# Will this change to a Trainium2 kernel pass its check?

The kernel runs 3 model parts in a row (loftr, citri, dsdec) on the 8 cores of one Trainium2 chip. It is written with Tile and Bass and kept as a source tree under src/, which a build step joins into one file. The check builds it, runs it in the instruction-level simulator with the race detector on, and compares the outputs with a reference. The source before the change passes.

## The change

~~~diff
--- a/src/citri/down.py
+++ b/src/citri/down.py
@@ -25,7 +25,6 @@
         if o == 0:
             stream.wait(nc.tensor, k, WDOWN)
             nc.tensor.wait_ge(k.small.bdown, 16)
-            nc.tensor.wait_ge(k.act, act)
             for i in range(8):
                 nc.tensor.matmul(out[i], a.brow[:, i // 4, i % 4 * 128:i % 4 * 128 + 128], a.pat[:], start=i == 0, stop=False, skip_group_check=True)
         elif o > 1:
--- a/src/citri/norm.py
+++ b/src/citri/norm.py
@@ -7,21 +7,19 @@
         engine.wait_ge(k.pe, pe - 2 + i)
         for src, b, c, m in conv.parts(a, i):
             copy(a.ub[:, b, c], src).then_inc(sem, 1)
-    n = u = n._replace(act=n.act + 4, dve=n.dve + 2)
-    n = fill(0, n)
-    nc.tensor.wait_ge(k.act, u.act)
-    nc.tensor.wait_ge(k.dve, u.dve)
-    n = norms.mean(k, n, a.ones10[:], 2, 128, [a.ub[:, b, :] for b in range(8)], a.mu2[:])
-    n = fill(1, n)
+    n = n._replace(act=n.act + 4, dve=n.dve + 2)
+    nc.tensor.wait_ge(k.act, n.act)
+    nc.tensor.wait_ge(k.dve, n.dve)
+    n = m = norms.mean(k, n, a.ones10[:], 2, 128, [a.ub[:, b, :] for b in range(8)], a.mu2[:])
+    n = fill(1, fill(0, n))
     spans = (slice(0, 3), slice(3, 6), slice(6, 8))
-    n = norms.center(k, n, [(src, a.c2[:, b, c], a.mu2[:, c], m) for i in range(3) for src, b, c, m in conv.parts(a, i)],
-                     [(a.c2[:, s, :], a.c2q[:, s, :], 2 * i + 2) for i, s in enumerate(spans)])
-    squares = n.act
+    n = c = norms.center(k, n, m.act, [(src, a.c2[:, b, cols], a.mu2[:, cols], count) for i in range(3) for src, b, cols, count in conv.parts(a, i)],
+                         [(a.c2[:, s, :], a.c2q[:, s, :], 2 * i + 2) for i, s in enumerate(spans)])
+    n = w = norms.weigh(k, n, a.c2, a.vc2, [(VEC["g_a"] + b, c.act - 2 + s // 3) for s, b in enumerate(ORDER)])
     n = fill(2, n)
-    n = norms.deviation(k, n, a.ones10[:], 3, 128, [(a.c2q[:, b, :], squares - 2 + b // 3) for b in range(8)], a.eps[:, 1:2], a.rs3[:])
-    act = n.act
+    n = d = norms.deviation(k, n, a.ones10[:], 3, 128, [(a.c2q[:, b, :], c.act - 2 + b // 3) for b in range(8)], a.eps[:, 1:2], a.rs3[:])
     n = fill(3, n)
-    return norms.scale(k, n, act, a.c2, a.rs3[:], a.h3, 128, a.vc2, [VEC["g_a"] + b for b in ORDER])
+    return norms.scale(k, n, d.act, w.dve, a.c2, a.rs3[:], a.h3, 128)
 def bias(k, n):
     k.nc.vector.wait_ge(k.act, n.act)
     bias = k.a.vc2[:, VEC["b_a"]:VEC["b_a"] + 8].rearrange("p (h q) -> p q h", h=2)
--- a/src/citri/up.py
+++ b/src/citri/up.py
@@ -13,7 +13,7 @@
         out = a.f32(o % 4)
         if o >= 4 or not own:
             nc.tensor.wait_ge(k.act, n.act + o - 3 if o >= 4 else free[o])
-        ready = [[(k.dve, dve - 7 + i), stream.landed(k, WUP + b // 4)] if own and o == 0 else [] for i, b in enumerate(ORDER)]
+        ready = [[(k.dve, dve - 1 + i // 4), stream.landed(k, WUP + b // 4)] if own and o == 0 else [] for i, b in enumerate(ORDER)]
         product(k, out[:, 0:width], ((block(a.wup, b, o), x[:, i, 0:width], *ready[i]) for i, b in enumerate(ORDER))).then_inc(k.pe, 1)
         if own:
             at = VEC["b_up"] + o
--- a/src/common/norms.py
+++ b/src/common/norms.py
@@ -7,15 +7,20 @@
     nc.scalar.wait_ge(k.pe, n.pe + 1)
     nc.scalar.copy(mu, out).then_inc(k.act, 1)
     return n._replace(pe=n.pe + 1, act=n.act + 1)
-def center(k, n, parts, squares):
+def center(k, n, act, parts, squares):
     nc = k.nc
-    nc.vector.wait_ge(k.act, n.act)
+    nc.vector.wait_ge(k.act, act)
     for src, out, mu, m in parts:
         nc.vector.tensor_tensor(out, src, spread(mu, 1, m), OP.subtract).then_inc(k.dve, 1)
     for src, out, after in squares:
         nc.scalar.wait_ge(k.dve, n.dve + after)
         nc.scalar.activation(out=out, in_=src, func=AF.Square).then_inc(k.act, 1)
     return n._replace(act=n.act + len(squares), dve=n.dve + len(parts))
+def weigh(k, n, c, vectors, blocks):
+    for b, (g, act) in enumerate(blocks):
+        k.nc.vector.wait_ge(k.act, act)
+        k.nc.vector.tensor_scalar(c[:, b, :], c[:, b, :], vectors[:, g:g + 1], None, OP.mult).then_inc(k.dve, 1)
+    return n._replace(dve=n.dve + len(blocks))
 def deviation(k, n, ones, bank, width, squares, eps, rstd):
     nc = k.nc
     out = k.a.f32(bank)[:, 0:width]
@@ -25,10 +30,11 @@
     nc.scalar.wait_ge(k.act, n.act + 1)
     nc.scalar.activation(out=rstd, in_=rstd, func=AF.Exp, scale=-0.5).then_inc(k.act, 1)
     return n._replace(pe=n.pe + 1, act=n.act + 2)
-def scale(k, n, act, c, rstd, out, width, vectors, gains):
-    nc = k.nc
-    nc.vector.wait_ge(k.act, act)
-    for b, g in enumerate(gains):
-        nc.vector.scalar_tensor_tensor(out[:, b, 0:width], c[:, b, :], vectors[:, g:g + 1], rstd, OP.mult, OP.mult).then_inc(k.dve, 1)
-    return n._replace(dve=n.dve + len(gains))
+def scale(k, n, act, dve, c, rstd, out, width):
+    m = c.shape[1] // 2
+    k.nc.vector.wait_ge(k.dve, dve)
+    k.nc.vector.wait_ge(k.act, act)
+    for s in (slice(0, m), slice(m, 2 * m)):
+        k.nc.vector.tensor_tensor(out[:, s, 0:width], c[:, s, :], spread(rstd, 1, m), OP.mult).then_inc(k.dve, 1)
+    return n._replace(dve=n.dve + 2)
 
--- a/src/dsdec/cache.py
+++ b/src/dsdec/cache.py
@@ -10,25 +10,26 @@
     k.nc.vector.tensor_copy(k.a.wukT[:].rearrange("p h c -> p (h c)"), k.a.bf(bank)).then_inc(k.dve, 1)
     return n._replace(dve=n.dve + 1)
 def turned(k, n, first, banks):
-    for i, (*pair, act, dve) in enumerate(banks):
+    for i, (*pair, one, two) in enumerate(banks):
         for h in range(2):
-            k.nc.tensor.wait_ge(*((k.dve, dve) if h else (k.act, act)))
+            k.nc.tensor.wait_ge(*(one, two)[h])
             if h == 0:
                 stream.wait(k.nc.tensor, k, LAT[first + i])
             cols = [slice(128 * (2 * h + c), 128 * (2 * h + c) + 128) for c in range(2)]
             transposes.turn(k, pair[h], ((k.a.lat[first + i][:, j, cols[c]], c * 512 + j * 128) for c in range(2) for j in range(4))).then_inc(k.pe, 1)
     return n._replace(pe=n.pe + 2 * len(banks))
-def copied(k, n, first, banks, pe, alone=False):
+def copied(k, n, first, banks, pe, alone=False, halves=(0, 1)):
     nc = k.nc
     act, dve = (nc.scalar, nc.scalar.copy, k.act), (nc.vector, nc.vector.tensor_copy, k.dve)
     for i, (*pair, _, _) in enumerate(banks):
-        for h, (engine, copy, sem) in enumerate((dve if alone else act, dve)):
+        for h in halves:
+            engine, copy, sem = (dve if alone else act, dve)[h]
             engine.wait_ge(k.pe, pe + 2 * i + h + 1)
             copy(k.a.latT[first + i][:, 2 * h:2 * h + 2, :].rearrange("p c s -> p (c s)"), k.a.bf(pair[h])).then_inc(sem, 1)
     m = len(banks)
-    return n._replace(act=n.act + (0 if alone else m), dve=n.dve + (2 * m if alone else m))
+    return n._replace(act=n.act + (0 if alone else m), dve=n.dve + (len(halves) * m if alone else m))
 def latents(k, n, first, banks):
-    banks = [(x, y, n.act + left, n.dve + left) for x, y, left in banks]
+    banks = [(x, y, (k.act, n.act + left), (k.dve, n.dve + left)) for x, y, left in banks]
     return copied(k, turned(k, n, first, banks), first, banks, n.pe)
 def rotary(k, n, banks):
     nc, a = k.nc, k.a
--- a/src/loftr/mlp.py
+++ b/src/loftr/mlp.py
@@ -14,14 +14,15 @@
     consts.warm(k, 1, 6)
     nc.tensor.wait_ge(k.act, n.act)
     nc.tensor.wait_ge(k.dve, n.dve)
-    n = norms.mean(k, n, a.ones5[:], 7, NP, [a.x1b[:, b, :] for b in range(4)], a.mu1[:])
+    n = m = norms.mean(k, n, a.ones5[:], 7, NP, [a.x1b[:, b, :] for b in range(4)], a.mu1[:])
     n = wait(n)
-    n = norms.center(k, n, [(half[h], a.c1[:, 2 * h:2 * h + 2, :], a.mu1[:], 2) for h in range(2)],
-                     [(a.c1[:, 2 * h:2 * h + 2, :], a.c1q[:, 2 * h:2 * h + 2, :], h + 1) for h in range(2)])
+    n = c = norms.center(k, n, m.act, [(half[h], a.c1[:, 2 * h:2 * h + 2, :], a.mu1[:], 2) for h in range(2)],
+                         [(a.c1[:, 2 * h:2 * h + 2, :], a.c1q[:, 2 * h:2 * h + 2, :], h + 1) for h in range(2)])
+    n = w = norms.weigh(k, n, a.c1, a.vc1, [(VEC["g_m"] + b, c.act - 1 + b // 2) for b in range(4)])
     n = filled(n)
-    n = norms.deviation(k, n, a.ones5[:], 0, NP, [(a.c1q[:, b, :], n.act - 1 + b // 2) for b in range(4)], a.eps[:, 0:1], a.rs2[:])
-    n = more(n)
-    return norms.scale(k, n, n.act, a.c1, a.rs2[:], a.h2, NP, a.vc1, [VEC["g_m"] + b for b in range(4)])
+    n = d = norms.deviation(k, n, a.ones5[:], 0, NP, [(a.c1q[:, b, :], c.act - 1 + b // 2) for b in range(4)], a.eps[:, 0:1], a.rs2[:])
+    n = more(n, m.act)
+    return norms.scale(k, n, d.act, w.dve, a.c1, a.rs2[:], a.h2, NP)
 def bias(k, n):
     k.nc.vector.wait_ge(k.act, n.act)
     k.nc.vector.tensor_copy(k.a.h2[:, :, NP:NP + 1], k.a.vc1[:, VEC["b_m"]:VEC["b_m"] + 4].unsqueeze(2)).then_inc(k.dve, 1)
@@ -33,7 +34,7 @@
         out = a.f32(1 + o % 4)
         if o >= 4:
             nc.tensor.wait_ge(k.act, n.act + o - 3)
-        product(k, out[:, 0:NP + 1], ((block(a.wmup, i, o), a.h2[:, i, :], *[(k.dve, n.dve - 3 + i)] * (o == 0)) for i in range(4))).then_inc(k.pe, 1)
+        product(k, out[:, 0:NP + 1], ((block(a.wmup, i, o), a.h2[:, i, :], *[(k.dve, n.dve - 1 + i // 2)] * (o == 0)) for i in range(4))).then_inc(k.pe, 1)
         at = VEC["b_mup"] + o
         nc.vector.wait_ge(k.pe, n.pe + o + 1)
         nc.vector.tensor_tensor(a.gb1[:, o:o + 1], out[:, NP:NP + 1], a.vc1[:, at:at + 1], OP.add).then_inc(k.dve, 1)
--- a/src/schedule.py
+++ b/src/schedule.py
@@ -75,10 +75,10 @@
         n = o = oproj.run(k, n, m.dve)
         n = mlp.bias(k, n)
         late = []
-        def more(n):
-            late.extend((n.pe, ((0, 7, n.act - 1, 0),)))
+        def more(n, act):
+            late.extend((n.pe, ((7, 0, (k.act, act), (k.act, n.act - 1)),)))
             return cache.turned(k, n, 1, late[1])
-        n = mlp.norm(k, n, *between(k, 0, (3, 4, 0, 0)), more)
+        n = mlp.norm(k, n, *between(k, 0, (3, 4, (k.act, 0), (k.act, 0))), more)
         n = mlp.up(k, n)
         n = cache.copied(k, n, 1, late[1], late[0], alone=True)
         vectors.vectors(k)
@@ -93,7 +93,7 @@
         c = n.pe
         n = norm2.bias(k, vectors.blank(k, n))
         k.nc.gpsimd.nop().then_inc(k.mark.begun, 1)
-        pe, one, two = [], ((4, 6, n.act + 5, 0),), []
+        pe, one, two = [], ((4, 6, (k.act, n.act + 5), (k.act, 0)),), []
         def fill(i, n):
             pe.append(n.pe)
             if i == 0:
@@ -101,8 +101,8 @@
             if i == 1:
                 return cache.turned(k, n, 2, one)
             if i == 2:
-                n = cache.copied(k, n, 2, one, pe[1], alone=True)
-                two.append((7, 4, 0, n.dve))
+                n = cache.copied(k, n, 2, one, pe[1], alone=True, halves=(0,))
+                two.append((7, 4, (k.act, 0), (k.dve, n.dve)))
                 return n
             k.nc.scalar.wait_ge(k.act, n.act)
             k.nc.scalar.nop().then_inc(k.mark.norm3, 1)
@@ -111,16 +111,16 @@
         n = norm2.run(k, n, c, fill)
         k.nc.vector.wait_ge(k.dve, n.dve)
         k.nc.vector.nop().then_inc(k.mark.h3, 1)
+        h3 = n.dve
+        n = cache.copied(k, n, 2, one, pe[1], alone=True, halves=(1,))
         k.nc.scalar.wait_ge(k.act, n.act)
         k.nc.scalar.nop().then_inc(k.mark.y0r, 1)
         close(k, n, "dense")
     k.tc.no_sync_barrier()
-    return n, pe[3], two
-def half(k, n, pe, two):
+    return n, h3, pe[3], two
+def half(k, n, dve, pe, two):
     with section(k, "pair", "01237", plan2.PAIR, ("gate", 3, "e2s psend", "45")):
         n = vectors.pad(k, n, k.a.wgate)
-        dve = n.dve
-        n = cache.copied(k, n, 3, two, pe)
         n = up.run(k, n, True, dve)
         n = vectors.gains(k, n, k.a.wq3, 0, 384, *(stream.landed(k, plan3.WQ + i) for i in range(stream.PIECES)))
         before = n.act
@@ -128,7 +128,7 @@
         stream.run(k, plan2.WSQ, [load2.squeeze(k), load3.keys(k), load2.excite(k)])
         load3.latent(k)
         n = up.run(k, n, False, free=[before - 3 + b for b in range(4)], between=down.rows(k, n, before))
-        n = n._replace(pe=n.pe + 1)
+        n = cache.copied(k, n._replace(pe=n.pe + 1), 3, two, pe)
         n = gate.sums(k, n, k.mark.gate)
         m, act = n, n.act
         n = down.partial(k, n, range(1), act)
~~~

## Review

The diff moves the copy of bank 6 of `one` and the copies of `two` and moves fill(0) behind norms.mean inside norm2.run, and most of these calls sit in src/schedule.py. Which counts, banks and sections surround the hunks at lines 75 to 128?

~~~text
$ cat -n src/schedule.py | sed -n '62,141p'
62	def second(k, n):
63	    a = k.a
64	    with section(k, "dense", "4567", plan1.DENSE + plan2.DENSE, ("begun", 1, "h3 y0r"), ("norm3", 1, "wup", "0123")):
65	        k.nc.sync.wait_ge(k.dve, n.dve - 3)
66	        up, rest = load.weights(k, "w_mup", "w_mdown")
67	        stream.run(k, plan1.WO, [*load.weights(k, "w_o"), load3.cache(k, 0), *stream.pieces(up), load3.cache(k, 1), *stream.pieces(rest)])
68	        n = conv.diagonals(k, n, range(8))
69	        n = down.begin(k, n)
70	        n = state.total(k, n)
71	        n = query.mix(k, n)
72	        m = n
73	        n = oproj.begin(k, n)
74	        n = load.columns(k, n)
75	        n = o = oproj.run(k, n, m.dve)
76	        n = mlp.bias(k, n)
77	        late = []
78	        def more(n):
79	            late.extend((n.pe, ((0, 7, n.act - 1, 0),)))
80	            return cache.turned(k, n, 1, late[1])
81	        n = mlp.norm(k, n, *between(k, 0, (3, 4, 0, 0)), more)
82	        n = mlp.up(k, n)
83	        n = cache.copied(k, n, 1, late[1], late[0], alone=True)
84	        vectors.vectors(k)
85	        n = vectors.turn(k, n)
86	        n = mlp.down(k, n)
87	        stream.run(k, plan2.WUP, [*load2.up(k), *(load3.cache(k, b) for b in range(2, 4))])
88	        stream.run(k, plan2.WDOWN, [load2.down(k, o.pe), *load3.queries(k)])
89	        down.bias(k)
90	        n, ready = conv.edges(k, n)
91	        n = load2.columns(k, vectors.columns(k, n, 2), 3)
92	        n = conv.run(k, n, ready)
93	        c = n.pe
94	        n = norm2.bias(k, vectors.blank(k, n))
95	        k.nc.gpsimd.nop().then_inc(k.mark.begun, 1)
96	        pe, one, two = [], ((4, 6, n.act + 5, 0),), []
97	        def fill(i, n):
98	            pe.append(n.pe)
99	            if i == 0:
100	                return out.copy(k, out.turn(k, n), n.pe + 2, (0,))
101	            if i == 1:
102	                return cache.turned(k, n, 2, one)
103	            if i == 2:
104	                n = cache.copied(k, n, 2, one, pe[1], alone=True)
105	                two.append((7, 4, 0, n.dve))
106	                return n
107	            k.nc.scalar.wait_ge(k.act, n.act)
108	            k.nc.scalar.nop().then_inc(k.mark.norm3, 1)
109	            k.nc.scalar.preload_act_table_set("gelu_apprx_tanh_and_others")
110	            return out.copy(k, cache.turned(k, n, 3, two), pe[0] + 2, (1, 2))
111	        n = norm2.run(k, n, c, fill)
112	        k.nc.vector.wait_ge(k.dve, n.dve)
113	        k.nc.vector.nop().then_inc(k.mark.h3, 1)
114	        k.nc.scalar.wait_ge(k.act, n.act)
115	        k.nc.scalar.nop().then_inc(k.mark.y0r, 1)
116	        close(k, n, "dense")
117	    k.tc.no_sync_barrier()
118	    return n, pe[3], two
119	def half(k, n, pe, two):
120	    with section(k, "pair", "01237", plan2.PAIR, ("gate", 3, "e2s psend", "45")):
121	        n = vectors.pad(k, n, k.a.wgate)
122	        dve = n.dve
123	        n = cache.copied(k, n, 3, two, pe)
124	        n = up.run(k, n, True, dve)
125	        n = vectors.gains(k, n, k.a.wq3, 0, 384, *(stream.landed(k, plan3.WQ + i) for i in range(stream.PIECES)))
126	        before = n.act
127	        stream.behind(k, 1)
128	        stream.run(k, plan2.WSQ, [load2.squeeze(k), load3.keys(k), load2.excite(k)])
129	        load3.latent(k)
130	        n = up.run(k, n, False, free=[before - 3 + b for b in range(4)], between=down.rows(k, n, before))
131	        n = n._replace(pe=n.pe + 1)
132	        n = gate.sums(k, n, k.mark.gate)
133	        m, act = n, n.act
134	        n = down.partial(k, n, range(1), act)
135	        n = gate.squeeze(k, n, k.mark.gate)
136	        n = vectors.gains(k, n, k.a.wkv, 0, 72, (k.small.latent, 16))
137	        n = down.partial(k, n, range(1, 8), act)
138	        close(k, n, "pair")
139	    return n
140	def third(k, n):
141	    a = k.a
~~~

These lines of src/schedule.py showed the fills, sections and banks (4, 6), (7, 4), (0, 7), and half taking pe and two. Who calls second, half, norms.center, norms.scale, norms.mean, cache.copied, cache.turned and cache.latents?

~~~text
$ grep -rnE 'norms\.|cache\.|half\(|second\(|between\(|down\.partial|down\.rows|out\.copy|out\.turn|def f32|def bf\b|def bf\(|def spread|def wait|k\.mark\.(h3|y0r|norm3|begun)|norm2\.run|up\.run' src
src/citri/down.py:24:    def between(o):
src/citri/norm.py:14:    n = norms.mean(k, n, a.ones10[:], 2, 128, [a.ub[:, b, :] for b in range(8)], a.mu2[:])
src/citri/norm.py:17:    n = norms.center(k, n, [(src, a.c2[:, b, c], a.mu2[:, c], m) for i in range(3) for src, b, c, m in conv.parts(a, i)],
src/citri/norm.py:21:    n = norms.deviation(k, n, a.ones10[:], 3, 128, [(a.c2q[:, b, :], squares - 2 + b // 3) for b in range(8)], a.eps[:, 1:2], a.rs3[:])
src/citri/norm.py:24:    return norms.scale(k, n, act, a.c2, a.rs3[:], a.h3, 128, a.vc2, [VEC["g_a"] + b for b in ORDER])
src/citri/up.py:28:            between(o)
src/citri/pair.py:6:        exchange.to_partner(k, ((k.mark.h3, 1),), k.a.h3p[:], k.a.h3[:], k.pair.h3, k.pair.credit, more)
src/schedule.py:39:        n = p = kv.second(k, n, 0, ready)
src/schedule.py:45:        n = p = kv.second(k, n, 1)
src/schedule.py:56:def between(k, b, bank):
src/schedule.py:58:    def wait(n):
src/schedule.py:60:        return cache.turned(k, n, b, (bank,))
src/schedule.py:61:    return wait, lambda n: cache.copied(k, n, b, (bank,), before[0], alone=True)
src/schedule.py:62:def second(k, n):
src/schedule.py:80:            return cache.turned(k, n, 1, late[1])
src/schedule.py:81:        n = mlp.norm(k, n, *between(k, 0, (3, 4, 0, 0)), more)
src/schedule.py:83:        n = cache.copied(k, n, 1, late[1], late[0], alone=True)
src/schedule.py:95:        k.nc.gpsimd.nop().then_inc(k.mark.begun, 1)
src/schedule.py:100:                return out.copy(k, out.turn(k, n), n.pe + 2, (0,))
src/schedule.py:102:                return cache.turned(k, n, 2, one)
src/schedule.py:104:                n = cache.copied(k, n, 2, one, pe[1], alone=True)
src/schedule.py:108:            k.nc.scalar.nop().then_inc(k.mark.norm3, 1)
src/schedule.py:110:            return out.copy(k, cache.turned(k, n, 3, two), pe[0] + 2, (1, 2))
src/schedule.py:111:        n = norm2.run(k, n, c, fill)
src/schedule.py:113:        k.nc.vector.nop().then_inc(k.mark.h3, 1)
src/schedule.py:115:        k.nc.scalar.nop().then_inc(k.mark.y0r, 1)
src/schedule.py:119:def half(k, n, pe, two):
src/schedule.py:123:        n = cache.copied(k, n, 3, two, pe)
src/schedule.py:124:        n = up.run(k, n, True, dve)
src/schedule.py:130:        n = up.run(k, n, False, free=[before - 3 + b for b in range(4)], between=down.rows(k, n, before))
src/schedule.py:134:        n = down.partial(k, n, range(1), act)
src/schedule.py:137:        n = down.partial(k, n, range(1, 8), act)
src/schedule.py:145:        t = cache.turn_keys(k, n, 5)
src/schedule.py:146:        n = gate.excite(k, t, lambda n: cache.copy_keys(k, n, 5, t.pe))
src/schedule.py:155:        n = cache.rotary(k, n, (1, 2, 3))
src/schedule.py:157:        n = cache.latents(k, n, 4, ((4, 0, 0), (5, 1, 0)))
src/schedule.py:203:    n, *two = second(k, n)
src/schedule.py:204:    pair.norm(k, lambda arm: rows.arm_sends(k, arm, out.places(k, k.y0), k.far.y0, k.sent.y0, ((k.mark.y0r, 1),)), k.y0[:, :], a.y0r[:])
src/schedule.py:206:    n = half(k, n, *two)
src/schedule.py:212:        rows.landed(k, k.y0, a.y0r[:], k.far.y0, pieces[0], (k.mark.y0r, 1), k.mark.y0)
(49 lines in all)
~~~

The grep showed line 203 unpacking with a star and line 206 passing on, so half gets h3, pe and two in order, and cache.turned is reached through the between helper of lines 56 to 61. What order of waits and increments does src/common/norms.py give, beginning with norms.mean, now that fills move around them?

~~~text
$ cat -n src/common/norms.py | sed -n '1,36p'
1	from src.common.ops import AF, OP, spread
2	from src.common.gemm import product
3	def mean(k, n, ones, bank, width, rounded, mu):
4	    nc = k.nc
5	    out = k.a.f32(bank)[:, 0:width]
6	    product(k, out, ((ones, r) for r in rounded)).then_inc(k.pe, 1)
7	    nc.scalar.wait_ge(k.pe, n.pe + 1)
8	    nc.scalar.copy(mu, out).then_inc(k.act, 1)
9	    return n._replace(pe=n.pe + 1, act=n.act + 1)
10	def center(k, n, parts, squares):
11	    nc = k.nc
12	    nc.vector.wait_ge(k.act, n.act)
13	    for src, out, mu, m in parts:
14	        nc.vector.tensor_tensor(out, src, spread(mu, 1, m), OP.subtract).then_inc(k.dve, 1)
15	    for src, out, after in squares:
16	        nc.scalar.wait_ge(k.dve, n.dve + after)
17	        nc.scalar.activation(out=out, in_=src, func=AF.Square).then_inc(k.act, 1)
18	    return n._replace(act=n.act + len(squares), dve=n.dve + len(parts))
19	def deviation(k, n, ones, bank, width, squares, eps, rstd):
20	    nc = k.nc
21	    out = k.a.f32(bank)[:, 0:width]
22	    product(k, out, ((ones, s, (k.act, after)) for s, after in squares)).then_inc(k.pe, 1)
23	    nc.scalar.wait_ge(k.pe, n.pe + 1)
24	    nc.scalar.activation(out=rstd, in_=out, func=AF.Ln, bias=eps).then_inc(k.act, 1)
25	    nc.scalar.wait_ge(k.act, n.act + 1)
26	    nc.scalar.activation(out=rstd, in_=rstd, func=AF.Exp, scale=-0.5).then_inc(k.act, 1)
27	    return n._replace(pe=n.pe + 1, act=n.act + 2)
28	def scale(k, n, act, c, rstd, out, width, vectors, gains):
29	    nc = k.nc
30	    nc.vector.wait_ge(k.act, act)
31	    for b, g in enumerate(gains):
32	        nc.vector.scalar_tensor_tensor(out[:, b, 0:width], c[:, b, :], vectors[:, g:g + 1], rstd, OP.mult, OP.mult).then_inc(k.dve, 1)
33	    return n._replace(dve=n.dve + len(gains))
~~~

The same grep showed line 100 with out.copy and out.turn as fill 0, which the diff moves after norms.mean, so the file of the y0 output matters. Which file holds out.turn under loftr, and which bank and waits does it use in lines 1 to 40 of src/loftr/out.py?

~~~text
$ cat -n src/loftr/out.py | sed -n '1,40p'
1	from src.citri.config import OWN_IN
2	from src.common import transposes
3	C = (152, 32)
4	PIECES = ((OWN_IN[0], 4, 0, 0), (C, 5, 0, 0), (OWN_IN[1], 5, 512, 32))
5	def turn(k, n):
6	    for i, ((first, m), bank, at, _) in enumerate(PIECES):
7	        ins = transposes.turn(k, bank, ((k.a.y0c[:, b, first:first + m], at + b * 128) for b in range(4)))
8	        if i != 1:
9	            ins.then_inc(k.pe, 1)
10	    return n._replace(pe=n.pe + 2)
11	def copy(k, n, pe, pieces):
12	    for i in pieces:
13	        (_, m), bank, at, row = PIECES[i]
14	        k.nc.scalar.wait_ge(k.pe, pe - 1 + min(i, 1))
15	        k.nc.scalar.copy(k.a.y0r[row:row + m, min(i, 1), :], k.a.bf(bank)[:m, at:at + 512]).then_inc(k.act, 1)
16	    return n._replace(act=n.act + len(pieces))
17	def places(k, every):
18	    return [[(every[96 + 116 * r:212 + 116 * r, :], k.a.y0r[0:116, 0, :]), (every[12 * r:12 * r + 12, :], k.a.y0r[32:44, 1, :]),
19	             (every[1024 + 32 * r:1056 + 32 * r, :], k.a.y0r[0:32, 1, :])] for r in range(8)]
20	SPANS = ((12, 96), (212, 1024), (1056, 1280))
~~~

The same grep showed norm2.run as the caller of the fills, and the diff edits src/citri/norm.py. What stands before the fills in that file, which engines fill a.ub, and which counts do the waits take?

~~~text
$ cat -n src/citri/norm.py | sed -n '1,40p'
1	from src.citri import conv
2	from src.citri.config import ORDER, VEC
3	from src.common import consts, norms
4	def run(k, n, pe, fill):
5	    nc, a = k.nc, k.a
6	    for i, (engine, copy, sem) in enumerate(((nc.scalar, nc.scalar.copy, k.act), (nc.vector, nc.vector.tensor_copy, k.dve), (nc.scalar, nc.scalar.copy, k.act))):
7	        engine.wait_ge(k.pe, pe - 2 + i)
8	        for src, b, c, m in conv.parts(a, i):
9	            copy(a.ub[:, b, c], src).then_inc(sem, 1)
10	    n = u = n._replace(act=n.act + 4, dve=n.dve + 2)
11	    n = fill(0, n)
12	    nc.tensor.wait_ge(k.act, u.act)
13	    nc.tensor.wait_ge(k.dve, u.dve)
14	    n = norms.mean(k, n, a.ones10[:], 2, 128, [a.ub[:, b, :] for b in range(8)], a.mu2[:])
15	    n = fill(1, n)
16	    spans = (slice(0, 3), slice(3, 6), slice(6, 8))
17	    n = norms.center(k, n, [(src, a.c2[:, b, c], a.mu2[:, c], m) for i in range(3) for src, b, c, m in conv.parts(a, i)],
18	                     [(a.c2[:, s, :], a.c2q[:, s, :], 2 * i + 2) for i, s in enumerate(spans)])
19	    squares = n.act
20	    n = fill(2, n)
21	    n = norms.deviation(k, n, a.ones10[:], 3, 128, [(a.c2q[:, b, :], squares - 2 + b // 3) for b in range(8)], a.eps[:, 1:2], a.rs3[:])
22	    act = n.act
23	    n = fill(3, n)
24	    return norms.scale(k, n, act, a.c2, a.rs3[:], a.h3, 128, a.vc2, [VEC["g_a"] + b for b in ORDER])
25	def bias(k, n):
26	    k.nc.vector.wait_ge(k.act, n.act)
27	    bias = k.a.vc2[:, VEC["b_a"]:VEC["b_a"] + 8].rearrange("p (h q) -> p q h", h=2)
28	    k.nc.vector.tensor_copy(k.a.h3[:, :, 128].rearrange("p (q h) -> p q h", h=2), bias).then_inc(k.dve, 1)
29	    return n._replace(dve=n.dve + 1)
~~~

These three files showed fill 0 copying bank 4 on the scalar engine, at the fifth k.act step of old line 100 but the sixth once norms.mean comes first, while line 96 still waits n.act + 5. The hazards are an overwrite of bank 4, y0c against c2, bank 4 in half, and the wait dropped in down.py. What do the tile plans say of y0c and c2?

~~~text
$ grep -rnE 'def turn\(|def turned|def section|def close|def bf|f32 ?=|bf ?=|\.bf\(|\.f32\(|y0c|\bc2q?\b|brow|def parts|def product' src
src/citri/down.py:15:    k.nc.sync.dma_start(out=k.a.brow[0:1, 0:2, :].rearrange("o i c -> o (i c)"), in_=k.ins["citri_b_down0"].rearrange("(o c) -> o c", o=1)).then_inc(k.small.bdown, 16)
src/citri/down.py:18:    out = [a.f32(BANK)[:, o * W:o * W + W] for o in range(8)]
src/citri/down.py:30:                nc.tensor.matmul(out[i], a.brow[:, i // 4, i % 4 * 128:i % 4 * 128 + 128], a.pat[:], start=i == 0, stop=False, skip_group_check=True)
src/citri/down.py:40:        out = a.f32(o % 4)[:, 0:128]
src/citri/down.py:55:        out = k.a.f32(6 + o // 4)
src/citri/down.py:66:        src = a.f32(6 + h)[:, o % 4 * 128:o % 4 * 128 + 128]
src/citri/norm.py:17:    n = norms.center(k, n, [(src, a.c2[:, b, c], a.mu2[:, c], m) for i in range(3) for src, b, c, m in conv.parts(a, i)],
src/citri/norm.py:18:                     [(a.c2[:, s, :], a.c2q[:, s, :], 2 * i + 2) for i, s in enumerate(spans)])
src/citri/norm.py:21:    n = norms.deviation(k, n, a.ones10[:], 3, 128, [(a.c2q[:, b, :], squares - 2 + b // 3) for b in range(8)], a.eps[:, 1:2], a.rs3[:])
src/citri/norm.py:24:    return norms.scale(k, n, act, a.c2, a.rs3[:], a.h3, 128, a.vc2, [VEC["g_a"] + b for b in ORDER])
src/citri/gate.py:10:    y = a.f32(BANK)[:, 0:8 * W].rearrange("p (b j c) -> p b j c", b=8, j=2)
src/citri/gate.py:22:    out = a.f32(4)[:, 0:1]
src/citri/gate.py:42:        ins = nc.tensor.matmul(a.f32(4)[:, o:o + 1], a.wex[:, o * 128:o * 128 + 128], a.sqb[:], start=True, stop=True)
src/citri/gate.py:45:    nc.vector.tensor_tensor(a.gl[:, 1, :], a.f32(4)[:, 0:8], a.vc2[:, VEC["b_ex"]:VEC["b_ex"] + 8], OP.add).then_inc(k.dve, 1)
src/citri/plan.py:3:    "ones10 vc2 diag wdown vr3 vc3 csb cs turn ub mu2 c2 c2q rs3 pat qs qpad whose "
src/citri/plan.py:6:    "brow pat y0o gb2 h3 h3p hid2 vc2 wup wdown wsq wuk ysb wgate latT3 vc3 wq3 wkv wex "
src/citri/conv.py:15:        cols = a.y0c[:, 2 * h:2 * h + 2, first:first + m]
src/citri/conv.py:20:        nc.gpsimd.tensor_copy(a.y0o[:, :, at:at + m], a.y0c[:, :, first:first + m]).then_inc(k.pool, 1)
src/citri/conv.py:29:        out = a.f32(BANKS[s // 3])[:, (s % 3) * CONV_N:(s % 3 + 1) * CONV_N]
src/citri/conv.py:30:        ins = product(k, out, ((a.diag[:, b, j, :], a.y0c[:, b % 4, FIRST + j:FIRST + j + CONV_N]) for j in range(TAPS)))
src/citri/conv.py:35:def parts(a, i):
src/citri/conv.py:37:    bank = a.f32(BANKS[i])[:, 0:m * CONV_N].rearrange("p (b c) -> p b c", b=m)
src/citri/up.py:13:        out = a.f32(o % 4)
src/citri/load.py:17:    k.nc.scalar.copy(k.a.vc2[:, 0:88], k.a.bf(7)[:, 0:88]).then_inc(mark, 1)
src/citri/out.py:1:def turn(k, n, dve, mark):
src/citri/out.py:5:        ins = nc.tensor.transpose(a.bf(6)[:, b * 128:b * 128 + 128], a.y1T[:, b, :], a.ident[:])
src/citri/out.py:8:    nc.scalar.copy(a.y1r[:], a.bf(6)).then_inc(mark, 1)
src/citri/pair.py:9:def parts(k, n):
src/common/arena.py:15:    ("e0", [128, 184], BF), ("edge", [128, 4], F32), ("eps", [128, 4], F32), ("brow", [128, 4, 512], BF),
src/common/arena.py:27:KEEP = [("y0c", [128, 4, 184], BF), ("y0o", [128, 4, 128], BF), ("y0r", [128, 2, 512], BF)]
src/common/arena.py:29:    ("ub", [128, 8, 128], BF), ("c2", [128, 8, 128], BF), ("c2q", [128, 8, 128], BF), ("mu2", [128, 128], F32), ("rs3", [128, 128], F32),
src/common/arena.py:74:    put("psend", spots["c2"][0], PSEND, 2048)
src/common/arena.py:103:    def bf(self, i):
src/common/sections.py:2:def section(k, name, banks, names, *ready):
src/common/sections.py:7:def close(k, n, name):
src/common/gemm.py:1:def product(k, out, pieces, start=True, stop=True, shared=False):
src/common/consts.py:9:    for t, v in ((a.ones5[:], 1 / 512), (a.brow[:], 0.0), (a.e0[:], 0.0)):
src/common/consts.py:25:        k.nc.tensor.matmul(k.a.f32(bank)[:, 0:128], k.a.ones5[:], k.a.ones5[:], start=True, stop=True)
src/common/consts.py:43:def turn(k, n, rows, count, bank, out):
src/common/consts.py:47:    nc.scalar.activation(out=out, in_=a.bf(bank)[:, 0:count], func=AF.Copy).then_inc(k.act, 1)
(116 lines in all)
~~~

The diff changes cache.turned to take a semaphore and count pair per half, and line 102 of src/schedule.py runs it on bank 4. Which waits precede its transposes, and which columns of the bank does it write in src/dsdec/cache.py?

~~~text
$ cat -n src/dsdec/cache.py | sed -n '1,50p'
1	from src.common import stream
2	from src.dsdec.plan import LAT, ROT, WUK
3	from src.common import transposes
4	def turn_keys(k, n, bank):
5	    stream.wait(k.nc.tensor, k, WUK)
6	    transposes.turn(k, bank, ((k.a.wuk[:, c, h, :], h * 512 + c * 128) for h in range(2) for c in range(4))).then_inc(k.pe, 1)
7	    return n._replace(pe=n.pe + 1)
8	def copy_keys(k, n, bank, pe):
9	    k.nc.vector.wait_ge(k.pe, pe)
10	    k.nc.vector.tensor_copy(k.a.wukT[:].rearrange("p h c -> p (h c)"), k.a.bf(bank)).then_inc(k.dve, 1)
11	    return n._replace(dve=n.dve + 1)
12	def turned(k, n, first, banks):
13	    for i, (*pair, act, dve) in enumerate(banks):
14	        for h in range(2):
15	            k.nc.tensor.wait_ge(*((k.dve, dve) if h else (k.act, act)))
16	            if h == 0:
17	                stream.wait(k.nc.tensor, k, LAT[first + i])
18	            cols = [slice(128 * (2 * h + c), 128 * (2 * h + c) + 128) for c in range(2)]
19	            transposes.turn(k, pair[h], ((k.a.lat[first + i][:, j, cols[c]], c * 512 + j * 128) for c in range(2) for j in range(4))).then_inc(k.pe, 1)
20	    return n._replace(pe=n.pe + 2 * len(banks))
21	def copied(k, n, first, banks, pe, alone=False):
22	    nc = k.nc
23	    act, dve = (nc.scalar, nc.scalar.copy, k.act), (nc.vector, nc.vector.tensor_copy, k.dve)
24	    for i, (*pair, _, _) in enumerate(banks):
25	        for h, (engine, copy, sem) in enumerate((dve if alone else act, dve)):
26	            engine.wait_ge(k.pe, pe + 2 * i + h + 1)
27	            copy(k.a.latT[first + i][:, 2 * h:2 * h + 2, :].rearrange("p c s -> p (c s)"), k.a.bf(pair[h])).then_inc(sem, 1)
28	    m = len(banks)
29	    return n._replace(act=n.act + (0 if alone else m), dve=n.dve + (2 * m if alone else m))
30	def latents(k, n, first, banks):
31	    banks = [(x, y, n.act + left, n.dve + left) for x, y, left in banks]
32	    return copied(k, turned(k, n, first, banks), first, banks, n.pe)
33	def rotary(k, n, banks):
34	    nc, a = k.nc, k.a
35	    stream.wait(nc.tensor, k, ROT)
36	    for i in range(3):
37	        bank = a.bf(banks[i])
38	        transposes.turn(k, banks[i], ((a.rot[:, 2 * i + b, j, :], b * 512 + j * 128) for b in range(2) for j in range(4))).then_inc(k.pe, 1)
39	        engine, copy, sem = ((nc.scalar, nc.scalar.copy, k.act) if i == 1 else (nc.vector, nc.vector.tensor_copy, k.dve))
40	        engine.wait_ge(k.pe, n.pe + i + 1)
41	        copy(a.rotT[:, 2 * i:2 * i + 2, :].rearrange("p b s -> p (b s)"), bank[0:64, :]).then_inc(sem, 1)
42	    return n._replace(pe=n.pe + 3, act=n.act + 1, dve=n.dve + 2)
~~~

The diff removes a k.act wait in src/citri/down.py. Which banks does down.rows write, and which other waits stand before its first matmul?

~~~text
$ cat -n src/citri/down.py | sed -n '1,50p'
1	from src.citri.config import NEXT, SUM, VEC
2	from src.citri.pair import HALF
3	from src.citri.plan import WDOWN
4	from src.common import stream
5	from src.common.gemm import block, product
6	from src.common.ops import AF, OP
7	W, BANK = 14, 5
8	def begin(k, n):
9	    a = k.a
10	    k.nc.gpsimd.memset(a.pat[:, 0:6], 1.0).then_inc(k.pool, 1)
11	    k.nc.gpsimd.memset(a.pat[:, 6:7], 128.0).then_inc(k.pool, 1)
12	    k.nc.gpsimd.memset(a.pat[:, 7:14], 0.0).then_inc(k.pool, 1)
13	    return n._replace(pool=n.pool + 3)
14	def bias(k):
15	    k.nc.sync.dma_start(out=k.a.brow[0:1, 0:2, :].rearrange("o i c -> o (i c)"), in_=k.ins["citri_b_down0"].rearrange("(o c) -> o c", o=1)).then_inc(k.small.bdown, 16)
16	def rows(k, n, act):
17	    nc, a = k.nc, k.a
18	    out = [a.f32(BANK)[:, o * W:o * W + W] for o in range(8)]
19	    def piece(i):
20	        nc.tensor.wait_ge(k.act, act + i + 1)
21	        for o in range(8):
22	            ins = nc.tensor.matmul(out[o], block(a.wdown, i, o), a.hid2[:, i, :, NEXT.start:SUM + 1:2], start=False, stop=i == 7, skip_group_check=True)
23	        return ins
24	    def between(o):
25	        if o == 0:
26	            stream.wait(nc.tensor, k, WDOWN)
27	            nc.tensor.wait_ge(k.small.bdown, 16)
28	            nc.tensor.wait_ge(k.act, act)
29	            for i in range(8):
30	                nc.tensor.matmul(out[i], a.brow[:, i // 4, i % 4 * 128:i % 4 * 128 + 128], a.pat[:], start=i == 0, stop=False, skip_group_check=True)
31	        elif o > 1:
32	            piece(o - 2)
33	        if o == 7:
34	            piece(6)
35	            piece(7).then_inc(k.pe, 1)
36	    return between
37	def partial(k, n, blocks, act):
38	    nc, a = k.nc, k.a
39	    for i, o in enumerate(blocks):
40	        out = a.f32(o % 4)[:, 0:128]
41	        if o >= 4:
42	            nc.tensor.wait_ge(k.act, act + o - 3)
43	        product(k, out, ((block(a.wdown, i, o), a.hid2[:, i, 1, 0:128]) for i in range(8))).then_inc(k.pe, 1)
44	        at = VEC["b_down"] + o
45	        bias = a.vc2[:, at:at + 1]
46	        (nc.scalar if o < 5 else nc.vector).wait_ge(k.pe, n.pe + i + 1)
47	        if o < 5:
48	            nc.scalar.activation(out=a.psend[:, o, :], in_=out, func=AF.Identity, bias=bias).then_inc(k.act, 1)
49	        else:
50	            nc.vector.tensor_scalar(a.psend[:, o, :], out, bias, None, OP.add).then_inc(k.dve, 1)
~~~

Line 15 of src/dsdec/cache.py makes n.act + 5 the k.act guard for bank 4, and line 19 writes offsets c*512 + j*128; line 28 of src/citri/down.py is the dropped wait. Which memory do bf and f32 give for a bank, and where do c2 and y0c lie in src/common/arena.py?

~~~text
$ cat -n src/common/arena.py | sed -n '56,112p'
56	DIAG = [("diag", [128, 8, 11, 128], BF)]
57	DIAGB = [*((f"latT{b}", [128, 4, 512], BF) for b in range(3, 6)), ("wo3", [128, 16, 256], BF)]
58	LATE = [("wdown3", [128, 24, 256], BF)]
59	OWN = [("wq3", [128, 16, 384], BF), ("wsq", [128, 8, 128], BF), ("wex", [128, 1024], BF), *((f"lat{b}", [128, 4, 512], BF) for b in range(6)),
60	       ("rot", [128, 6, 4, 64], BF),
61	       ("wkv", [128, 16, 72], BF), ("wuk", [128, 4, 2, 128], BF), ("wukT", [128, 2, 512], BF)]
62	def plan():
63	    spots, marks = {}, {}
64	    def put(mark, base, items, room=None):
65	        got, end = lay(base, *items)
66	        assert room is None or end <= base + room, (mark, end - base, room)
67	        spots.update(got)
68	        marks[mark] = end
69	        return end
70	    a = put("const", BASE, CONST)
71	    b = max(put("act1", a, ACT1), put("act3", a, ACT3))
72	    c = put("keep", b, KEEP)
73	    d = put("act2", c, ACT2)
74	    put("psend", spots["c2"][0], PSEND, 2048)
75	    put("act3b", c, ACT3B, 12832)
76	    e = put("w1", d, W1)
77	    put("w1b", d, W1B, e - d)
78	    put("w1c", d, W1C, e - d)
79	    f = put("w2", e, W2)
80	    put("w2b", e, W2B, f - e)
81	    h = put("w3", f, W3)
82	    put("w3b", f, W3B, h - f)
83	    f = put("w4", h, W4)
84	    g = put("diag", f, DIAG)
85	    put("diagb", f, DIAGB, g - f)
86	    put("own", g, OWN)
87	    put("late", g, LATE, 12288)
88	    return spots, marks
89	class Arena:
90	    def __init__(self, nc):
91	        spots, marks = plan()
92	        0 and print({k: v - BASE for k, v in marks.items()}, "room", END - BASE)
93	        self.slab = nc.alloc_sbuf_tensor("slab", [128, (END - BASE) // 2 - 64], BF)
94	        for name, (offset, shape, dtype) in spots.items():
95	            setattr(self, name, nc.alloc_sbuf_tensor_at(name, shape, dtype, offset=offset))
96	        self.lat, self.latT, self.wuv = ([getattr(self, f"{name}{b}") for b in range(count)] for name, count in (("lat", 6), ("latT", 6), ("wuv", 4)))
97	        self.y2r = [getattr(self, f"y2r{q}") for q in range(4)]
98	        self.bank = [nc.alloc_psum_tensor(f"bank{i}", [128, 512], F32) for i in range(BANKS)]
99	    def pick(self, names, banks=""):
100	        return [getattr(self, n)[:] for n in names.split()] + [self.bank[int(b)][:] for b in banks]
101	    def f32(self, i):
102	        return self.bank[i][:]
103	    def bf(self, i):
104	        return self.bank[i][:].bitcast(BF)
~~~

The rows function in src/citri/down.py runs as between(o) inside up.run, and its matmuls at o == 0 open bank 5, which out.copy read before. Which k.act wait stands ahead of between(0) in src/citri/up.py when own is False?

~~~text
$ cat -n src/citri/up.py | sed -n '1,36p'
1	from src.citri.config import ORDER, SUM, VEC
2	from src.citri.pair import HALF
3	from src.citri.plan import WUP
4	from src.common import stream
5	from src.common.gemm import block, product
6	from src.common.ops import AF, OP
7	def run(k, n, own, dve=0, free=(), between=None):
8	    nc, a = k.nc, k.a
9	    x, j, width = (a.h3, 0, 129) if own else (a.h3p, 1, 128)
10	    if not own:
11	        nc.tensor.wait_ge(k.pair.h3, HALF)
12	    for o in range(8):
13	        out = a.f32(o % 4)
14	        if o >= 4 or not own:
15	            nc.tensor.wait_ge(k.act, n.act + o - 3 if o >= 4 else free[o])
16	        ready = [[(k.dve, dve - 7 + i), stream.landed(k, WUP + b // 4)] if own and o == 0 else [] for i, b in enumerate(ORDER)]
17	        product(k, out[:, 0:width], ((block(a.wup, b, o), x[:, i, 0:width], *ready[i]) for i, b in enumerate(ORDER))).then_inc(k.pe, 1)
18	        if own:
19	            at = VEC["b_up"] + o
20	            nc.vector.wait_ge(k.pe, n.pe + o + 1)
21	            nc.vector.tensor_tensor(a.gb2[:, o:o + 1], out[:, 128:129], a.vc2[:, at:at + 1], OP.add).then_inc(k.dve, 1)
22	            nc.scalar.wait_ge(k.dve, n.dve + o + 1)
23	        nc.scalar.wait_ge(k.pe, n.pe + o + 1)
24	        with nc.allow_low_precision(reason="sums of 128 positions as operands of PE"):
25	            nc.scalar.activation(out=a.hid2[:, o, j, 0:128], in_=out[:, 0:128], func=AF.Gelu_apprx_tanh, bias=a.gb2[:, o:o + 1],
26	                                 accum_out=a.hid2[:, o, j, SUM:SUM + 1]).then_inc(k.act, 1)
27	        if between:
28	            between(o)
29	    return n._replace(pe=n.pe + 8, act=n.act + 8, dve=n.dve + (8 if own else 0))
~~~

The diff delays the copies of banks 7 and 4 until just before gate.sums, and the grep showed src/citri/gate.py lines 22 and 42 writing bank 4. Which waits stand between the copy of bank 4 and that write?

~~~text
$ cat -n src/citri/gate.py | sed -n '1,50p'
1	from src.citri.config import NEXT, VEC
2	from src.citri.down import BANK, W
3	from src.citri.plan import WEX, WSQ
4	from src.common import exchange, stream
5	from src.common.ops import AF, AX, OP, spread
6	from src.common.gemm import product
7	ROWS, X, SQ = slice(0, 96), slice(96, 120), 120
8	def sums(k, n, mark):
9	    nc, a = k.nc, k.a
10	    y = a.f32(BANK)[:, 0:8 * W].rearrange("p (b j c) -> p b j c", b=8, j=2)
11	    nc.gpsimd.wait_ge(k.pool, n.pool)
12	    nc.gpsimd.tensor_copy(a.e2s[:, X].rearrange("p (b c) -> p b c", b=4), a.y0o[:, :, NEXT]).then_inc(mark, 1)
13	    nc.vector.wait_ge(k.pe, n.pe)
14	    with nc.allow_low_precision(reason="sums of all positions as operands of PE"):
15	        nc.vector.tensor_reduce(a.ysb[:], y[:, :, :, 6], AX.X, OP.add).then_inc(k.dve, 1)
16	    nc.vector.tensor_copy(a.e2s[:, ROWS].rearrange("p (b j c) -> p b j c", b=8, j=2), y[:, :, :, 0:6]).then_inc(mark, 1)
17	    return n._replace(dve=n.dve + 1)
18	def squeeze(k, n, mark):
19	    nc, a = k.nc, k.a
20	    stream.wait(nc.tensor, k, WSQ)
21	    nc.tensor.wait_ge(k.dve, n.dve)
22	    out = a.f32(4)[:, 0:1]
23	    product(k, out, ((a.wsq[:, i, :], a.ysb[:, i:i + 1]) for i in range(8))).then_inc(k.pe, 1)
24	    nc.vector.wait_ge(k.pe, n.pe + 1)
25	    nc.vector.tensor_copy(a.e2s[:, SQ:SQ + 1], out).then_inc(mark, 1)
26	    return n._replace(pe=n.pe + 1)
27	def gather(k):
28	    exchange.broadcast(k.tc, (k.a.e2r[:], k.a.e2s[:], exchange.GATHER))
29	def excite(k, n, more):
30	    nc, a = k.nc, k.a
31	    nc.vector.tensor_reduce(a.sq[:, 0:1], a.e2r[:, :, SQ], AX.X, OP.add).then_inc(k.dve, 1)
32	    nc.scalar.wait_ge(k.dve, n.dve + 1)
33	    nc.scalar.activation(out=a.sqb[:], in_=a.sq[:, 0:1], func=AF.Relu, scale=1 / 1024, bias=a.vc2[:, VEC["b_sq"]:VEC["b_sq"] + 1]).then_inc(k.act, 1)
34	    parts = a.e2r[:, :, ROWS].rearrange("p (q h) (b j c) -> p h j b q c", h=2, b=8, j=2)
35	    for h in range(2):
36	        out = a.x3f[:].rearrange("p b (q h c) -> p h b q c", q=4, h=2)[:, h]
37	        nc.vector.tensor_tensor(out, parts[:, h, 0], parts[:, 1 - h, 1], OP.add).then_inc(k.dve, 1)
38	    n, act = more(n._replace(act=n.act + 1, dve=n.dve + 3)), n.act + 1
39	    stream.wait(nc.tensor, k, WEX)
40	    nc.tensor.wait_ge(k.act, act)
41	    for o in range(8):
42	        ins = nc.tensor.matmul(a.f32(4)[:, o:o + 1], a.wex[:, o * 128:o * 128 + 128], a.sqb[:], start=True, stop=True)
43	    ins.then_inc(k.pe, 1)
44	    nc.vector.wait_ge(k.pe, n.pe + 1)
45	    nc.vector.tensor_tensor(a.gl[:, 1, :], a.f32(4)[:, 0:8], a.vc2[:, VEC["b_ex"]:VEC["b_ex"] + 8], OP.add).then_inc(k.dve, 1)
46	    nc.scalar.wait_ge(k.dve, n.dve + 1)
47	    nc.scalar.activation(out=a.gl[:, 1, :], in_=a.gl[:, 1, :], func=AF.Tanh, scale=0.5).then_inc(k.act, 1)
48	    nc.scalar.preload_act_table_set("natural_log_exp_and_others")
49	    nc.vector.wait_ge(k.act, n.act + 1)
50	    nc.vector.scalar_tensor_tensor(a.gl[:, 2, :], a.gl[:, 1, :], 1.0, a.gl[:, 0, :], OP.add, OP.mult).then_inc(k.dve, 1)
~~~

Lines 7 of src/loftr/out.py and 19 of src/dsdec/cache.py both write through transposes.turn, whose body was not shown yet. Does transposes.turn itself wait on anything, and does stream.wait hold any k.act wait, per their lines in src/common?

~~~text
$ grep -rnE 'transpose\(|wait_ge|def (turn|wait|run|landed|behind)\(' src/common
src/common/sections.py:9:        engine.wait_ge(sem, count)
src/common/gemm.py:5:            k.nc.tensor.wait_ge(sem, value)
src/common/stream.py:2:def run(k, first, loads):
src/common/stream.py:6:            sp.wait_ge(k.ring[i % RING], 16 * (i // RING))
src/common/stream.py:8:            sp.wait_ge(sem, value)
src/common/stream.py:15:def landed(k, i):
src/common/stream.py:17:def wait(engine, k, i, count=1):
src/common/stream.py:19:        engine.wait_ge(*landed(k, i + j))
src/common/stream.py:24:def behind(k, i):
src/common/stream.py:25:    k.nc.sync.wait_ge(k.go, i)
src/common/rows.py:10:            pool.wait_ge(sem, value)
src/common/rows.py:20:            k.nc.gpsimd.wait_ge(sem, engines(arm, 0, few) * count)
src/common/rows.py:21:def landed(k, every, own, far, count, ready, mark):
src/common/rows.py:25:        sp.wait_ge(sem, value)
src/common/consts.py:11:    nc.vector.wait_ge(k.dve, n.dve + 3)
src/common/consts.py:15:    nc.gpsimd.wait_ge(k.pool, n.pool + 1)
src/common/consts.py:43:def turn(k, n, rows, count, bank, out):
src/common/consts.py:46:    nc.scalar.wait_ge(k.pe, n.pe + 1)
src/common/transposes.py:1:def turn(k, bank, pieces):
src/common/transposes.py:4:        ins = k.nc.tensor.transpose(k.a.bf(bank)[0:m, at:at + n], src, k.a.ident[0:n, 0:n])
src/common/exchange.py:16:            pool.wait_ge(sem, value)
src/common/softmax.py:3:    k.nc.vector.wait_ge(k.pe, pe)
src/common/softmax.py:7:    k.nc.vector.wait_ge(k.dve, n.dve)
src/common/softmax.py:12:    act.wait_ge(k.dve, dve)
src/common/softmax.py:18:    v.wait_ge(k.act, act)
src/common/softmax.py:20:    v.wait_ge(k.dve, n.dve + 1)
src/common/softmax.py:22:    v.wait_ge(k.dve, n.dve + 2)
src/common/norms.py:7:    nc.scalar.wait_ge(k.pe, n.pe + 1)
src/common/norms.py:12:    nc.vector.wait_ge(k.act, n.act)
src/common/norms.py:16:        nc.scalar.wait_ge(k.dve, n.dve + after)
src/common/norms.py:23:    nc.scalar.wait_ge(k.pe, n.pe + 1)
src/common/norms.py:25:    nc.scalar.wait_ge(k.act, n.act + 1)
src/common/norms.py:30:    nc.vector.wait_ge(k.act, act)
~~~

The src/common result showed transposes.turn issuing transposes at line 4 with no wait_ge in its file, so the guard on bank 4 is line 15 of src/dsdec/cache.py, followed by the wait for lat. Does the check show that n.act + 5, now met by the copy to mu2, lets the tensor engine overwrite bank 4 while out.copy reads it?

## Verdict

1. The change puts norms.mean before fill(0) in src/citri/norm.py, but the guard of `one` in src/schedule.py:96 stays at k.act n.act + 5.
2. Before: four scalar copies to a.ub (norm.py:10), then out.copy piece 0 (schedule.py:100) made step 5. The wait therefore covered the read of bank 4 (loftr/out.py:4, 15).
3. Now: the four copies, then the copy to mu2 (norms.py:8) is step 5, and piece 0 is step 6. The tensor engine runs out.turn, meets n.act + 5, waits for lat (a load) and transposes into bank 4 (cache.py:15-19). Columns c*512 + j*128 for c 0 and 1 cover piece 0, columns 0 to 511. transposes.turn adds no wait. Nothing read orders this write after the scalar read.
4. Dropped wait in down.py:28: up.py:15 waits for free[0], before - 3, a gelu of the first up.run, later on the scalar engine than out.copy of bank 5. Closed.
5. Delayed copy of bank 4: gate.py:21 waits for k.dve n.dve, which counts it. Closed.
6. up.py waits dve - 1 + i // 4, matching the two steps of scale. Closed.
7. c2 against y0c: center no longer waits for out.turn; separate lists at arena.py:27 and 29 likely keep them apart. Open, same class.
8. Bank 0 and 7 copy order after mlp.up (schedule.py:83): not every later user was read. Open.
The third step weighs most: data race on bank 4.

Forecast: data race.

## The check

~~~text
tile_stack_loftr_citri_dsdec.py: 49 modules, 1736 lines
E   concourse.bass_interp.WorkerRaceCondition: Worker process crashed during simulation: 1 (exit code 1), 2 (exit code 1), 3 (exit code 1), 4 (exit code 1), 5 (exit code 1), 6 (exit code 1), 7 (exit code 1), 8 (exit code 1)
E   Worker 1 raised bass_rust.PsumBankConflict: PSUM bank conflict (core 0): PE WRITE(bank4) and the earlier Activation READ(bank4) both use PSUM bank 4, partitions 0-31, and nothing orders them: the earlier instruction is Activation instruction #57 and engine PE is only synchronized with Activation instructions through #56. Two engines may not access one 2048-byte PSUM bank within the same 32-partition quadrant at the same time, reads included and whether or not their bytes overlap (here partitions 0-115 on Activation and 0-127 on PE): the bank is one single-ported RAM per partition and the hardware does not arbitrate. On trn2 the NEFF runs to completion and NRT reports TRAINIUM_NC_ERROR_TYPE_PSUM_COLLISION (NRT_EXEC_COMPLETED_WITH_ERR, code 1004), a colliding read can return corrupted data and a colliding Activation or DVE write is mostly dropped; measured for every pairing of a PE write, an Activation read or write and a DVE read or write in one block, clean across quadrants and across banks. Order the two with a semaphore wait, or put them on different banks. (neuron-cc's schedul
E   Prior Instruction I-1094 : ACT TensorCopy wait:S[at_pe]>=46 out=[dt.bfloat16@timed_kernel/y0r_173_set:[[1024, 116], [1, 512]]] in=[dt.bfloat16@bank4_set:[[1024, 116], [1, 512]]]  update:S[at_act]++1 layer=timed_kernel
E   Current Instruction I-1097 :  PE Matmult wait:S[ring6]>=32 out=[dt.bfloat16@bank4_set:[[1024, 128], [1, 128]]] in=[dt.bfloat16@timed_kernel/ident_94_set:[[128, 128], [1, 128]], dt.bfloat16@timed_kernel/lat2_236_set:[[2048, 128], [1, 128]]] start_tensor_calc=True stop_tensor_calc=True is_transpose=True tile_size=(128, 128) tile_position=(0, 0)  layer=timed_kernel
E   Prior READ AP: PhysicalAccessPattern(ap=[[1024, 116], [1, 512]], offset=0, dtype=dt.bfloat16, dynamic_ap_info=None, memref='bank4', memsetref='bank4_set', shape_register=None, bass_ap=None)
E   Current WRITE AP: PhysicalAccessPattern(ap=[[1024, 128], [1, 128]], offset=0, dtype=dt.bfloat16, dynamic_ap_info=None, memref='bank4', memsetref='bank4_set', shape_register=None, bass_ap=None)
E   Prior Instruction Traceback:
E     File "test_sim_stack_loftr_citri_dsdec.py", line 1161, in test_tile_stack_loftr_citri_dsdec
E       _rtest()
E     File "test_sim_stack_loftr_citri_dsdec.py", line 867, in test_tile_stack_loftr_citri_dsdec
E       _ret = tile_stack_loftr_citri_dsdec_kernel(tc, ins, outs)
E     File "src/main.py:9, in tile_stack_loftr_citri_dsdec_kernel
E       schedule__run(common_kernel__Kernel(tc, ins, outs))
E     File "src/schedule.py:203, in schedule__run
E       n, *two = schedule__second(k, n)
E     File "src/schedule.py:111, in schedule__second
E       n = citri_norm__run(k, n, c, fill)
E     File "src/citri/norm.py:14, in citri_norm__run
E       n = fill(1, fill(0, n))
E     File "src/schedule.py:100, in fill
E       return loftr_out__copy(k, loftr_out__turn(k, n), n.pe + 2, (0,))
E     File "src/loftr/out.py:15, in loftr_out__copy
E       k.nc.scalar.copy(k.a.y0r[row:row + m, min(i, 1), :], k.a.bf(bank)[:m, at:at + 512]).then_inc(k.act, 1)
E   Current Instruction Traceback:
E     File "test_sim_stack_loftr_citri_dsdec.py", line 1161, in test_tile_stack_loftr_citri_dsdec
E       _rtest()
E     File "test_sim_stack_loftr_citri_dsdec.py", line 867, in test_tile_stack_loftr_citri_dsdec
E       _ret = tile_stack_loftr_citri_dsdec_kernel(tc, ins, outs)
E     File "src/main.py:9, in tile_stack_loftr_citri_dsdec_kernel
E       schedule__run(common_kernel__Kernel(tc, ins, outs))
E     File "src/schedule.py:203, in schedule__run
E       n, *two = schedule__second(k, n)
E     File "src/schedule.py:111, in schedule__second
E       n = citri_norm__run(k, n, c, fill)
E     File "src/citri/norm.py:14, in citri_norm__run
E       n = fill(1, fill(0, n))
E     File "src/schedule.py:102, in fill
E       return dsdec_cache__turned(k, n, 2, one)
E     File "src/dsdec/cache.py:19, in dsdec_cache__turned
E       common_transposes__turn(k, pair[h], ((k.a.lat[first + i][:, j, cols[c]], c * 512 + j * 128) for c in range(2) for j in range(4))).then_inc(k.pe, 1)
E     File "src/common/transposes.py:4, in common_transposes__turn
E       ins = k.nc.tensor.transpose(k.a.bf(bank)[0:m, at:at + n], src, k.a.ident[0:n, 0:n])
E   (The other workers' errors are in this exception's `raised`, and on stderr.)
1 failed
~~~

## Finding the cause

The check confirmed the overwrite: scalar instruction 57 reads bank 4 for y0r while the tensor engine is synchronized through 56. Does src/schedule.py at lines 93 to 111 now hold the + 5 count of `one` unchanged?

~~~text
$ cat -n src/schedule.py | sed -n '74,121p'
74	        n = load.columns(k, n)
75	        n = o = oproj.run(k, n, m.dve)
76	        n = mlp.bias(k, n)
77	        late = []
78	        def more(n, act):
79	            late.extend((n.pe, ((7, 0, (k.act, act), (k.act, n.act - 1)),)))
80	            return cache.turned(k, n, 1, late[1])
81	        n = mlp.norm(k, n, *between(k, 0, (3, 4, (k.act, 0), (k.act, 0))), more)
82	        n = mlp.up(k, n)
83	        n = cache.copied(k, n, 1, late[1], late[0], alone=True)
84	        vectors.vectors(k)
85	        n = vectors.turn(k, n)
86	        n = mlp.down(k, n)
87	        stream.run(k, plan2.WUP, [*load2.up(k), *(load3.cache(k, b) for b in range(2, 4))])
88	        stream.run(k, plan2.WDOWN, [load2.down(k, o.pe), *load3.queries(k)])
89	        down.bias(k)
90	        n, ready = conv.edges(k, n)
91	        n = load2.columns(k, vectors.columns(k, n, 2), 3)
92	        n = conv.run(k, n, ready)
93	        c = n.pe
94	        n = norm2.bias(k, vectors.blank(k, n))
95	        k.nc.gpsimd.nop().then_inc(k.mark.begun, 1)
96	        pe, one, two = [], ((4, 6, (k.act, n.act + 5), (k.act, 0)),), []
97	        def fill(i, n):
98	            pe.append(n.pe)
99	            if i == 0:
100	                return out.copy(k, out.turn(k, n), n.pe + 2, (0,))
101	            if i == 1:
102	                return cache.turned(k, n, 2, one)
103	            if i == 2:
104	                n = cache.copied(k, n, 2, one, pe[1], alone=True, halves=(0,))
105	                two.append((7, 4, (k.act, 0), (k.dve, n.dve)))
106	                return n
107	            k.nc.scalar.wait_ge(k.act, n.act)
108	            k.nc.scalar.nop().then_inc(k.mark.norm3, 1)
109	            k.nc.scalar.preload_act_table_set("gelu_apprx_tanh_and_others")
110	            return out.copy(k, cache.turned(k, n, 3, two), pe[0] + 2, (1, 2))
111	        n = norm2.run(k, n, c, fill)
112	        k.nc.vector.wait_ge(k.dve, n.dve)
113	        k.nc.vector.nop().then_inc(k.mark.h3, 1)
114	        h3 = n.dve
115	        n = cache.copied(k, n, 2, one, pe[1], alone=True, halves=(1,))
116	        k.nc.scalar.wait_ge(k.act, n.act)
117	        k.nc.scalar.nop().then_inc(k.mark.y0r, 1)
118	        close(k, n, "dense")
119	    k.tc.no_sync_barrier()
120	    return n, h3, pe[3], two
121	def half(k, n, dve, pe, two):
~~~

The verdict left c2 against y0c open, since center no longer waits for out.turn, which reads y0c. Do the lists and the memory order in src/common/arena.py, lines 1 to 56, place c2, c2q and y0c apart?

~~~text
$ cat -n src/common/arena.py | sed -n '1,56p'
1	from src.common.ops import BF, F32
2	BASE, END = 16640, 229344
3	BANKS = 8
4	def lay(base, *items):
5	    out = {}
6	    for name, shape, dtype in items:
7	        size = 4 if dtype == F32 else 2
8	        for n in shape[1:]:
9	            size *= n
10	        out[name] = (base, shape, dtype)
11	        base += -(-size // 32) * 32
12	    return out, base
13	CONST = [
14	    ("ident", [128, 128], BF), ("ones5", [128, 128], BF), ("ones10", [128, 128], BF), ("ones11", [128, 128], BF),
15	    ("e0", [128, 184], BF), ("edge", [128, 4], F32), ("eps", [128, 4], F32), ("brow", [128, 4, 512], BF),
16	    ("vr1", [8, 128], BF), ("vr1b", [20, 128], BF), ("vc1", [128, 28], F32), ("vr2", [88, 128], BF), ("vr2b", [57, 128], BF), ("vc2", [128, 145], F32),
17	    ("vr3", [36, 128], BF), ("vc3", [128, 36], F32), ("turn", [64, 64], BF),
18	    ("whose", [96, 2, 6], BF), ("cs", [64, 2], F32), ("csb", [64, 2], BF),
19	]
20	ACT1 = [
21	    ("x", [128, 2, 512], BF), ("xh", [128, 2, 512], BF), ("st1", [128, 2, 6], F32), ("mv1", [128, 2, 2], F32), ("rs1", [128, 2], F32),
22	    ("hT", [128, 4, 192], BF), ("neg", [128, 2, 512], F32), ("ek", [128, 2, 512], BF), ("kk", [128, 2, 512], BF), ("vv", [128, 2, 4, 129], BF),
23	    ("ssend", [128, 4, 65], BF), ("sall", [128, 8, 260], BF), ("sn", [128, 4, 128], BF), ("sd", [128, 4, 128], BF),
24	    ("qT", [128, 4, 184], BF), ("mixT", [128, 4, 184], BF), ("x1b", [128, 4, 184], BF), ("c1", [128, 4, 184], BF), ("c1q", [128, 4, 184], BF),
25	    ("mu1", [128, 184], F32), ("rs2", [128, 184], F32), ("h2", [128, 4, 185], BF), ("gb1", [128, 8], F32), ("hid1", [128, 8, 184], BF),
26	]
27	KEEP = [("y0c", [128, 4, 184], BF), ("y0o", [128, 4, 128], BF), ("y0r", [128, 2, 512], BF)]
28	ACT2 = [
29	    ("ub", [128, 8, 128], BF), ("c2", [128, 8, 128], BF), ("c2q", [128, 8, 128], BF), ("mu2", [128, 128], F32), ("rs3", [128, 128], F32),
30	    ("h3", [128, 8, 129], BF), ("gb2", [128, 8], F32), ("h3p", [128, 8, 129], BF),
31	    ("hid2", [128, 8, 2, 132], BF), ("pat", [128, 14], BF), ("precv", [128, 8, 128], BF), ("ysb", [128, 8], BF),
32	    ("e2s", [128, 121], BF), ("e2r", [128, 8, 121], BF), ("sq", [128, 4], F32), ("sqb", [128, 1], BF), ("gl", [128, 3, 8], F32),
33	    ("y1T", [128, 8, 128], BF), ("y1r", [128, 1024], BF),
34	]
35	ACT3 = [
36	    ("x3f", [128, 8, 48], F32), ("x3", [128, 8, 48], BF), ("x3q", [128, 8, 48], BF), ("r3", [128, 48], F32), ("r3c", [48, 1], F32),
37	    ("qn", [128, 2, 48], BF), ("qr", [64, 2, 48], BF), ("qs", [128, 8, 10, 6], BF), ("qall", [128, 8, 10, 6], BF), ("qpad", [128, 5, 6, 32], BF),
38	    ("kvs", [48, 72], BF), ("kvall", [6, 8, 72], BF), ("latn", [6, 512], BF), ("lsq", [128, 24], BF), ("newg", [128, 4, 6], F32), ("lrs", [128, 6], F32), ("krt", [64, 6], BF),
39	    ("newT", [128, 5, 6], BF), ("P", [96, 2, 512], BF), ("smx", [96, 2, 6], F32), ("sown", [96, 2, 3], F32), ("snew", [96, 2], F32), ("dg", [96, 2, 96], BF), ("PT", [128, 2, 4, 96], BF), ("pn", [96, 2, 6], BF), ("PTn", [6, 2, 96], BF), ("ctxT", [128, 4, 96], BF),
40	    ("y2T", [128, 16, 48], BF), *((f"y2r{q}", [48, 512], BF) for q in range(4)), ("rotT", [64, 6, 512], BF),
41	]
42	PSEND = [("psend", [128, 8, 128], BF)]
43	ACT3B = [
44	    ("mixs", [128, 16, 6], BF), ("mixall", [128, 8, 96], BF), ("os", [128, 2, 48], BF), ("oall", [128, 8, 96], BF),
45	    ("xn", [128, 16, 48], F32), ("xnq", [128, 16, 48], BF), ("xg2", [128, 16, 48], BF), ("r4", [128, 48], F32),
46	    ("gt", [128, 3, 48], F32), ("tt", [128, 3, 48], F32), ("ut", [128, 3, 48], F32), ("hid3", [128, 3, 48], BF), ("fs", [128, 96], BF),
47	]
48	W1 = [("wk", [128, 4, 512], BF), ("wv", [128, 4, 512], BF), ("wq", [128, 4, 512], BF), ("wo", [128, 4, 512], BF)]
49	W1B = [("wdown", [128, 8, 1024], BF)]
50	W1C = [("wupg", [128, 16, 384], BF)]
51	W2 = [("wmup", [128, 4, 1024], BF), ("wmdown", [128, 8, 512], BF)]
52	W2B = [("wgate", [128, 16, 384], BF), ("hidall", [128, 8, 144], BF), ("fall", [128, 8, 96], BF)]
53	W3 = [("wup", [128, 8, 1024], BF)]
54	W3B = [(f"wuv{b}", [128, 2048], BF) for b in range(4)]
55	W4 = [(f"latT{b}", [128, 4, 512], BF) for b in range(3)]
56	DIAG = [("diag", [128, 8, 11, 128], BF)]
~~~

The verdict left banks 0 and 7 after mlp.up open, since their copies on the vector engine now come in the reverse order. Which functions under src/citri write banks 0 or 7?

~~~text
$ grep -rnE 'BANKS? ?=|BANKS =|bf\([0-9]|f32\([0-9]|def (columns|blank|turn|edges|vectors|down)\(|consts\.turn|transposes\.turn|tensor\.wait_ge' src
src/citri/down.py:7:W, BANK = 14, 5
src/citri/down.py:20:        nc.tensor.wait_ge(k.act, act + i + 1)
src/citri/down.py:27:            nc.tensor.wait_ge(k.small.bdown, 16)
src/citri/down.py:41:            nc.tensor.wait_ge(k.act, act + o - 3)
src/citri/down.py:54:        out = k.a.f32(6 + o // 4)
src/citri/down.py:57:            k.nc.tensor.wait_ge(k.pair.parts, HALF)
src/citri/down.py:65:        src = a.f32(6 + h)[:, o % 4 * 128:o % 4 * 128 + 128]
src/citri/norm.py:11:    nc.tensor.wait_ge(k.act, n.act)
src/citri/norm.py:12:    nc.tensor.wait_ge(k.dve, n.dve)
src/citri/gate.py:21:    nc.tensor.wait_ge(k.dve, n.dve)
src/citri/gate.py:22:    out = a.f32(4)[:, 0:1]
src/citri/gate.py:40:    nc.tensor.wait_ge(k.act, act)
src/citri/gate.py:42:        ins = nc.tensor.matmul(a.f32(4)[:, o:o + 1], a.wex[:, o * 128:o * 128 + 128], a.sqb[:], start=True, stop=True)
src/citri/gate.py:45:    nc.vector.tensor_tensor(a.gl[:, 1, :], a.f32(4)[:, 0:8], a.vc2[:, VEC["b_ex"]:VEC["b_ex"] + 8], OP.add).then_inc(k.dve, 1)
src/citri/conv.py:4:BANKS = (0, 1, 7)
src/citri/conv.py:11:def edges(k, n):
src/citri/conv.py:28:            nc.tensor.wait_ge(sem, value)
src/citri/up.py:11:        nc.tensor.wait_ge(k.pair.h3, HALF)
src/citri/up.py:15:            nc.tensor.wait_ge(k.act, n.act + o - 3 if o >= 4 else free[o])
src/citri/load.py:5:def down(k, o):
src/citri/load.py:11:def vectors(k):
src/citri/load.py:14:    k.nc.tensor.wait_ge(k.small.taps, 16)
src/citri/load.py:15:    transposes.turn(k, 7, ((k.a.vr2[0:88, :], 0),)).then_inc(k.pe, 1)
src/citri/load.py:17:    k.nc.scalar.copy(k.a.vc2[:, 0:88], k.a.bf(7)[:, 0:88]).then_inc(mark, 1)
src/citri/load.py:19:def columns(k, n, bank):
src/citri/load.py:20:    k.nc.tensor.wait_ge(k.small.citri, 112)
src/citri/load.py:21:    n = consts.turn(k, n, k.a.vr2b, 49, bank, k.a.vc2[:, 88:137])
src/citri/out.py:1:def turn(k, n, dve, mark):
src/citri/out.py:4:        nc.tensor.wait_ge(k.dve, dve - 7 + max(b, 4))
src/citri/out.py:5:        ins = nc.tensor.transpose(a.bf(6)[:, b * 128:b * 128 + 128], a.y1T[:, b, :], a.ident[:])
src/citri/out.py:8:    nc.scalar.copy(a.y1r[:], a.bf(6)).then_inc(mark, 1)
src/schedule.py:23:        k.nc.tensor.wait_ge(k.dve, 1)
src/schedule.py:38:        k.nc.tensor.wait_ge(k.pool, 3)
src/schedule.py:153:        k.nc.tensor.wait_ge(k.mark.qs, 2)
src/schedule.py:154:        k.nc.tensor.wait_ge(k.mark.kvs, 1)
src/schedule.py:170:        k.nc.tensor.wait_ge(k.act, p.act)
src/schedule.py:171:        k.nc.tensor.wait_ge(k.dve, p.dve)
src/common/arena.py:3:BANKS = 8
src/common/gemm.py:5:            k.nc.tensor.wait_ge(sem, value)
src/common/consts.py:26:def edges(k, engine, pid):
(126 lines in all)
~~~

Line 96 of src/schedule.py still counts + 5, and src/common/arena.py lines 27 and 29 put c2 and y0c in lists laid one after the other by lines 72 and 73, so that hazard closes. The grep showed conv on banks 0, 1 and 7, but not what frees 0 and 7 after mlp.up, so that stays open. Does the check pass once `one` counts the copy to mu2?

The message names a tensor-engine write to bank 4 (cache.py:19, through fill 1) against the earlier scalar read of bank 4 (loftr/out.py:15, through fill 0), with the tensor engine synchronized through instruction 56 while the read is instruction 57. In src/citri/norm.py the change runs norms.mean before fill(0). From entry, k.act now rises by four for the copies to a.ub, by one for the copy to mu2, and by one for piece 0 of y0r, so that piece is step 6. The guard of `one` at src/schedule.py:96 was left at n.act + 5, which was piece 0 in the old order and is now the copy to mu2. The wait at cache.py:15 can be met one step early, and nothing then keeps the transposes from overwriting a bank still being read.

~~~diff
--- a/src/schedule.py
+++ b/src/schedule.py
@@ -93,7 +93,7 @@
         c = n.pe
         n = norm2.bias(k, vectors.blank(k, n))
         k.nc.gpsimd.nop().then_inc(k.mark.begun, 1)
-        pe, one, two = [], ((4, 6, (k.act, n.act + 5), (k.act, 0)),), []
+        pe, one, two = [], ((4, 6, (k.act, n.act + 6), (k.act, 0)),), []
         def fill(i, n):
             pe.append(n.pe)
             if i == 0:
~~~

With n.act + 6 the tensor engine waits for the read of piece 0 from bank 4, and the scalar copy needs only earlier tensor steps, so no cycle should arise. The check likely passes; a further conflict on banks 0 or 7 is the remaining doubt.

~~~text
tile_stack_loftr_citri_dsdec.py: 49 modules, 1736 lines
Relative error of output 0 in the simulator: 2.839e-03
Relative error of output 1 in the simulator: 3.354e-03
Relative error of output 2 in the simulator: 4.728e-03
1 passed
~~~

## Why

In src/citri/norm.py the change runs norms.mean ahead of fill(0). Counted from the entry of norm2.run, k.act then rises by four for the copies to a.ub, by one for the copy to mu2, and by one for out.copy piece 0, which reads bank 4. The guard of `one` in src/schedule.py stayed at n.act + 5, so nothing ordered the transposes of cache.turned into bank 4 after that read. The check reported this pair as a PsumBankConflict: the read is Activation instruction 57, and PE was synchronized through 56. With only that count changed to n.act + 6, the check passed.

The guard of `one` on bank 4 held where its count equalled the k.act step of out.copy piece 0, fifth before the change and sixth in the passing version, and failed one step lower.

Read before the verdict: src/schedule.py:62-141, src/common/norms.py:1-36, src/loftr/out.py:1-40, src/citri/norm.py:1-40, src/dsdec/cache.py:1-50, src/citri/down.py:1-50, src/common/arena.py:56-112, src/citri/up.py:1-36, src/citri/gate.py:1-50.
